# Will this change to a Trainium2 kernel pass its check?

The kernel runs 3 model parts in a row (persimmon, moonl, qwen317) on the 8 cores of one Trainium2 chip. It is written with Tile and Bass and kept as a source tree under src/, which a build step joins into one file. The check builds it, runs it in the instruction-level simulator with the race detector on, and compares the outputs with a reference. The source before the change passes.

## The change

~~~diff
--- a/src/persimmon/attention.py
+++ b/src/persimmon/attention.py
@@ -100,7 +100,7 @@
                     normed[ahead + 1] = ln1.rows(ctx, plan, ahead + 1)
                 if len(turned_p) > 1:
                     mix_next()
-                if i >= c.TILES - 2:
+                if i >= c.TILES - 3:
                     warm.pe(ctx, 1, plan.w_o[0][:, 0, :], 0)
         while waiting or turned_p:
             if waiting:
~~~

## Review

The diff makes the warm.pe call in src/persimmon/attention.py fire one iteration earlier. This read is to find what the file holds ahead of the loop around it.

~~~text
$ cat -n src/persimmon/attention.py | sed -n '1,80p'
1	from concourse import mybir
2	from src.common import evac, order, softmax, turn, warm
3	from src.common.arena import Banks
4	from src.common.types import BF, CORES, F32, P
5	from src.persimmon import config as c
6	from src.persimmon import heads, ln1, loads, qkv
7	BEHIND, AHEAD = 2, 2
8	def scores(ctx, plan, i, h, ring):
9	    nc, n = ctx.nc, 128 * (i + 1)
10	    s = ring.next([P, max(n, 512)], F32)
11	    for a in range(0, n, 512):
12	        b = min(a + 512, n)
13	        nc.tensor.matmul(s[:, a:b], plan.qT[:, h, 128 * i : 128 * i + 128], plan.kT[:, h // 2, a:b], start=True, stop=b < n)
14	    nc.tensor.matmul(s[:, n - 128 : n], ctx.const.ident[:], ctx.const.mask[:], start=False, stop=True)
15	    return s
16	def turn_p(ctx, i, p, ps_t):
17	    ps, pT = ps_t.next([P, c.TILES, P], BF), ctx.tile("pT", [P, c.TILES, P], BF)
18	    turn.blocks(ctx, ps, p, 0, i + 1)
19	    evac.copy(ctx, pT[:, : i + 1, :], ps[:, : i + 1, :], on="act")
20	    return pT
21	def mix(ctx, plan, i, heads, out):
22	    for k in range(i + 1):
23	        for h, pT in heads:
24	            lo = 64 * (h % 2)
25	            ctx.nc.tensor.matmul(out[lo : lo + 64, :], plan.v[:, k, 64 * h : 64 * h + 64], pT[:, k, :], start=k == 0, stop=k == i)
26	def run(ctx, plan, begin_next):
27	    nc = ctx.nc
28	    plan.qT, plan.kT = ctx.tile("qT", [P, c.MY_HEADS, c.TOKENS], BF), ctx.tile("kT", [P, c.PAIRS, c.TOKENS], BF)
29	    nc.vector.memset(plan.qT[:], 0.0)
30	    plan.v = ctx.tile("v", [P, c.TILES, c.MY_COLS], BF)
31	    plan.send = ctx.tile("mix_out", [P, CORES, c.PAIRS, c.TILES, 16], BF)
32	    plan.h = ctx.tile("h", [P, c.KT, c.TOKENS], BF)
33	    ps_qk, ps_v, ps_t, ps_m = (Banks(ctx, name, [bank]) for name, bank in (("qk", 0), ("v", 1), ("turn", 6), ("mix", 7)))
34	    one_bank, two_banks, ps_ln = Banks(ctx, "s", [2, 3, 4]), Banks(ctx, "s2", [2, 4]), Banks(ctx, "ln1", [5])
35	    early, waiting, turned_p, turned, normed = Banks(ctx, "ln1", [2, 3, 4, 5]), [], [], {}, {}
36	    def turn_next():
37	        i, h, p = waiting.pop(0)
38	        turned_p.append((i, h, turn_p(ctx, i, p, ps_t)))
39	    def mix_next():
40	        (i, h, first), (_, _, second) = turned_p.pop(0), turned_p.pop(0)
41	        out = ps_m.next([P, P], F32)
42	        mix(ctx, plan, i, ((h, first), (h + 1, second)), out)
43	        evac.copy(ctx, plan.send[:, :, h // 2, i, :], out[:].rearrange("p (s j) -> p s j", j=16), on="dve")
44	    def after_quarter(project, n):
45	        if n == 1:
46	            turned[project.i] = heads.norm_and_turn(ctx, plan, project.i, project.qk)
47	        if n == 3:
48	            evac.copy(ctx, plan.v[:, project.i, :], project.v[:, 0, :], on="act")
49	    with ctx.tc.manual_schedule(engines={mybir.EngineType.PE}):
50	        normed[0] = ln1.rows(ctx, plan, 0)
51	        for half, on in enumerate(("act", "dve")):
52	            ln1.transpose(ctx, plan, 0, normed[0], half, early, on)
53	        warm.pe(ctx, 20, plan.xs[0][:, :512])
54	        ln1.share_moments(ctx, plan)
55	        ctx.const.rest(ctx, ctx.trigger)
56	        small_pieces = heads.load_tables(ctx, plan, slice(1, c.TILES), plan.moments_arrived)
57	        heads.tables(ctx, plan, slice(0, 1))
58	        order.behind(ctx, ctx.const.widen_first(), plan.own_moments, "DVE takes the moments ahead of the vectors")
59	        ctx.stream.hold(plan.moments_arrived)
60	        loads.x(ctx, plan, (2, 3, 4, 5))
61	        ctx.stream.hold(small_pieces)
62	        loads.o(ctx, plan)
63	        loads.own_rows(ctx, plan, small_pieces)
64	        ctx.const.load_later(ctx)
65	        bias_ring = Banks(ctx, "bias", [6, 7])
66	        for i in range(AHEAD):
67	            project = qkv.Project(ctx, plan, i, ps_qk, ps_v)
68	            for n in range(4):
69	                if i == 0 and n % 2 == 0:
70	                    qkv.bias_rows(ctx, plan, bias_ring, n // 2)
71	                    qkv.scale_weights(ctx, plan, n // 2)
72	                project.quarter(n)
73	                if i:
74	                    after_quarter(project, n)
75	            normed[i + 1] = ln1.rows(ctx, plan, i + 1)
76	            if i == 0:
77	                for n in range(4):
78	                    after_quarter(project, n)
79	                heads.tables(ctx, plan, slice(1, c.TILES))
80	            for half, on in enumerate(("act", "dve")):
~~~

The diff alone shows the guard going from TILES - 2 to TILES - 3. This read is to find what stands before and after the warm.pe call inside the loop.

~~~text
$ cat -n src/persimmon/attention.py | sed -n '80,150p'
80	            for half, on in enumerate(("act", "dve")):
81	                ln1.transpose(ctx, plan, i + 1, normed[i + 1], half, early, on)
82	        normed[AHEAD + 1] = ln1.rows(ctx, plan, AHEAD + 1)
83	        for i in range(c.TILES):
84	            qkv.transpose(ctx, plan, i, turned[i], ps_t)
85	            project = qkv.Project(ctx, plan, i + AHEAD, ps_qk, ps_v) if i + AHEAD < c.TILES else None
86	            for h in range(c.MY_HEADS):
87	                n, ahead = 128 * (i + 1), i + AHEAD + 1
88	                s = scores(ctx, plan, i, h, one_bank if n <= 512 else two_banks)
89	                p, one = ctx.tile("p", [P, c.TOKENS], BF), ctx.tile("one", [P, 4], F32)
90	                softmax.rows(ctx, p[:, :n], s[:, :n], one, nc.vector)
91	                waiting.append((i, h, p))
92	                if len(waiting) > BEHIND:
93	                    turn_next()
94	                if project:
95	                    project.quarter(h)
96	                    after_quarter(project, h)
97	                if h < 2 and ahead < c.TILES:
98	                    ln1.transpose(ctx, plan, ahead, normed[ahead], h, ps_ln, "act")
99	                if h == 2 and ahead + 1 < c.TILES:
100	                    normed[ahead + 1] = ln1.rows(ctx, plan, ahead + 1)
101	                if len(turned_p) > 1:
102	                    mix_next()
103	                if i >= c.TILES - 2:
104	                    warm.pe(ctx, 1, plan.w_o[0][:, 0, :], 0)
105	        while waiting or turned_p:
106	            if waiting:
107	                turn_next()
108	            if len(turned_p) > 1:
109	                mix_next()
110	        for begin in begin_next:
111	            begin()
112	        warm.pe(ctx, 4, plan.w_o[0][:, 0, :])
~~~

Line 2 of attention.py imports warm from src.common. This read is to find which bank the fourth argument 0 names, and how many matmuls warm.pe issues.

~~~text
$ cat -n src/common/warm.py | sed -n '1,30p'
1	from src.common.arena import Banks
2	from src.common.types import F32, P
3	BANK = 7
4	def pe(ctx, count, values, bank=BANK):
5	    ps = Banks(ctx, "warm", [bank]).next([P, 512], F32)
6	    for _ in range(count):
7	        ctx.nc.tensor.matmul(ps[:], ctx.const.ident[:], values, start=True, stop=True)
~~~

warm.pe takes a fresh tile of bank 0 and writes it with start=True; attention.py line 33 gives ps_qk bank 0 too. This read is to find how Banks.next places a tile.

~~~text
$ cat -n src/common/arena.py | sed -n '1,80p'
1	from contextlib import ExitStack
2	from src.common.places import PLACES, SBUF_KB
3	KB = 1024
4	BANK = 2 * KB
5	SIZE = {"bfloat16": 2, "float32": 4}
6	class Arena:
7	    def __init__(self, tc):
8	        self.stack, self.count, self.turns = ExitStack(), 0, {}
9	        self.sb = self.stack.enter_context(tc.sbuf_pool(name="arena", bufs=1))
10	        self.ps = self.stack.enter_context(tc.psum_pool(name="banks", bufs=1))
11	    def _tag(self, name):
12	        self.count += 1
13	        return f"{name}_{self.count}"
14	    def tile(self, name, shape, dtype):
15	        size, *slots = PLACES[name]
16	        turn = self.turns[name] = self.turns.get(name, -1) + 1
17	        offset, need = int(slots[turn % len(slots)] * KB), SIZE[dtype.name]
18	        for n in shape[1:]:
19	            need *= n
20	        assert need <= size * KB and offset + need <= SBUF_KB * KB and offset % 32 == 0, (name, need, size, offset)
21	        return self.sb.tile(shape, dtype, name=name, tag=self._tag(name), offset=offset)
22	    def bank(self, name, shape, dtype, bank):
23	        return self.ps.tile(shape, dtype, name=name, tag=self._tag(name), offset=bank * BANK)
24	    def close(self):
25	        self.stack.close()
26	class Banks:
27	    def __init__(self, ctx, name, banks):
28	        self.mem, self.name, self.banks, self.turn = ctx.mem, name, list(banks), 0
29	    def next(self, shape, dtype):
30	        bank = self.banks[self.turn % len(self.banks)]
31	        self.turn += 1
32	        return self.mem.bank(self.name, shape, dtype, bank)
~~~

Line 85 of attention.py makes a Project whenever i + AHEAD is below TILES, and AHEAD is 2, so i = TILES - 3 still has one. This read is to find when its qk and v tiles are taken and written.

~~~text
$ cat -n src/persimmon/qkv.py | sed -n '1,70p'
1	from src.common import evac, order, turn
2	from src.common.types import BF, F32, P
3	from src.persimmon import config as c
4	PARTS = ((0, 2), (2, 3))
5	def scale_weights(ctx, plan, part):
6	    lo, hi = PARTS[part]
7	    if part == 0:
8	        plan.w_qkv = ctx.tile("w_qkv", [P, 3, c.KT, c.MY_COLS], BF)
9	    for k in range(c.KT):
10	        mul = ctx.nc.vector.tensor_scalar_mul(plan.w_qkv[:, lo:hi, k, :], plan.w_in[part][:, :, k, :], ctx.const.col("persimmon_g_a", k))
11	        order.behind(ctx, mul, plan.own_moments, "DVE takes the own moments first")
12	def bias_rows(ctx, plan, ring, part):
13	    nc, (lo, hi) = ctx.nc, PARTS[part]
14	    if part == 0:
15	        plan.b_col = ctx.tile("b_col", [P, c.KT, 32], BF)
16	        nc.vector.memset(plan.b_col[:], 0.0)
17	        order.behind(ctx, nc.vector.tensor_copy(plan.b_col[:, :, 0:1], ctx.const.raw_cols("persimmon_b_a", c.KT).unsqueeze(2)),
18	                     plan.last_norm, "DVE takes the first tile first")
19	        plan.bias = ctx.tile("bias", [P, 3, c.MY_COLS], BF)
20	    ps = ring.next([P, hi - lo, c.MY_COLS], F32)
21	    for k in range(c.KT):
22	        g = k % 4
23	        nc.tensor.matmul(ps[32 * g : 32 * g + 32], plan.b_col[:, k, :], plan.w_in[part][:, :, k, :], start=k < 4,
24	                         stop=g > 0 and k >= c.KT - 4)
25	    nc.tensor.matmul(ps[0:32], ctx.const.ident[0:1, 0:32], plan.b_qkv[:, lo:hi], start=False, stop=True)
26	    evac.copy(ctx, plan.bias[:, lo:hi, :], ps[:])
27	class Project:
28	    def __init__(self, ctx, plan, i, ps_qk, ps_v):
29	        self.ctx, self.plan, self.i = ctx, plan, i
30	        self.qk, self.v = ps_qk.next([P, 2, c.MY_COLS], F32), ps_v.next([P, 1, c.MY_COLS], F32)
31	    def quarter(self, n):
32	        nc, plan, i = self.ctx.nc, self.plan, self.i
33	        out, lo, hi = ((self.qk, 0, 2), (self.v, 2, 3))[n // 2]
34	        for k in range(8 * (n % 2), 8 * (n % 2) + 8):
35	            nc.tensor.matmul(out[:], plan.h[:, k, 128 * i : 128 * i + 128], plan.w_qkv[:, lo:hi, k, :], start=k == 0, stop=False)
36	        if n % 2:
37	            nc.tensor.matmul(out[:], self.ctx.const.ones[:], plan.bias[:, lo:hi, :], start=False, stop=True)
38	def transpose(ctx, plan, i, rows, ps_t):
39	    ps, cols = ps_t.next([P, 4, P], BF), slice(128 * i, 128 * i + 128)
40	    turn.blocks(ctx, ps, rows, 0, 4)
41	    evac.copy(ctx, plan.kT[:, :, cols], ps[:, 2:4, :], on="act")
42	    for par, on in enumerate(("act", "dve")):
43	        half = slice(64 * par, 64 * par + 64)
44	        evac.copy(ctx, plan.qT[half, par::2, cols], ps[half, 0:2, :], on=on)
~~~

TILES and MY_HEADS bound the loops at lines 83 and 86 of attention.py, which imports them from src/persimmon/config.py. This read is to find their values.

~~~text
$ cat -n src/persimmon/config.py | sed -n '1,30p'
1	from src.common.types import CORES, OWN
2	TOKENS, WIDTH, HEADS, HEAD, HIDDEN = 768, 2048, 32, 64, 8192
3	ROT = 16
4	EPS = 1e-5
5	SCALE = 0.125
6	TILES = TOKENS // 128
7	KT = WIDTH // 128
8	MY_HEADS = HEADS // CORES
9	PAIRS = MY_HEADS // 2
10	MY_COLS = MY_HEADS * HEAD
11	MY_TOKENS = TILES * OWN
12	MY_HIDDEN = HIDDEN // CORES
13	HT = MY_HIDDEN // 128
14	EIGHT = ("core_a", "core_b", "hbm")
15	SHARDS = {
16	    "persimmon_w_q": (None, EIGHT), "persimmon_w_k": (None, EIGHT), "persimmon_w_v": (None, EIGHT),
17	    "persimmon_b_q": (EIGHT,), "persimmon_b_k": (EIGHT,), "persimmon_b_v": (EIGHT,),
18	    "persimmon_w_up": (None, EIGHT), "persimmon_b_up": (EIGHT,), "persimmon_w_down": (EIGHT, None),
19	}
20	def moments_tile(core):
21	    return core * 3 // 4
~~~

TILES is 768 // 128 = 6 and MY_HEADS 32 // 8 = 4, so i = 3 has Project 5 on bank 0. Hazards: the warm tile inside the open qk sum; a PE wait cycle; w_o[0] not yet arrived. This search is to find what docs/ says of a tile placed over a live tile and of release in a pool.

~~~text
$ grep -rnE 'overlap|releas|manual_schedule' docs
(library or docs, not printed)
~~~

The warm matmul reads plan.w_o[0], and arena.py places tiles by src/common/places.py. This read is to find which tiles share the kilobytes of w_o, so that the wait ahead of the w_o[0] load can be weighed.

~~~text
$ cat -n src/common/places.py | sed -n '1,60p'
1	SBUF_KB = 207.5
2	W, A = 16.5, 145.0
3	def _const(byte, size):
4	    return (size / 1024, byte / 1024)
5	CONST = {
6	    "ident": _const(0, 256), "mask": _const(256, 256), "ones": _const(512, 256), "pick": _const(768, 32),
7	    "vec": _const(800, 480), "eps": (32 / 1024, 1280 / 1024, 1312 / 1024), "own16": _const(1344, 32), "own": _const(1376, 192),
8	    "source": _const(9248, 96), "vec_rows": _const(1632, 256), "vec_raw": _const(1888, 256), "pick_i": _const(2848, 1152),
9	    "stats": (160 / 1024, *((2144 + 160 * i) / 1024 for i in range(4))),
10	    "rows": _const(4000, 4096),
11	    "x_own": _const(8096, 4096),
12	    "q_raw": _const(8096, 1024), "own_row": _const(9120, 64), "head": _const(9184, 32), "head_block": _const(9216, 32),
13	    "table": _const(12192, 3072), "swing": _const(15264, 1536),
14	    "m_turn_k": _const(12192, 512), "m_turn_q": _const(12704, 512), "m_cs": _const(13216, 256),
15	    "q_table": _const(13472, 2048), "of_batch": _const(15520, 1024),
16	}
17	PERSIMMON = {
18	    "w_qk_in": (16, W + 24), "w_v_in": (8, W + 40), "w_qkv": (24, W),
19	    "w_o": (16, *(W + 24 + 16 * a for a in range(4))),
20	    "w_up": (16, *(W + 88.5 + 16 * m for m in range(2))),
21	    "w_down": (8, W, W + 8, W + 16, W + 120.5),
22	    "h": (24, A), "b_qkv": (1.5, A + 59.5), "bias": (1.5, W + 124.5), "moments": (1 / 32, A + 56.5), "first_moments": (1 / 32, A + 56.625, A + 56.6875), "all_moments": (1 / 4, A + 56.75), "x_mine": (4, A + 47), "b_col": (1, A + 57),
23	    "x": (4, *(W + 88.5 + 4 * i for i in range(6))), "n1": (4, *(W + 112.5 + 4 * i for i in range(3))),
24	    "qT": (6, A + 24), "kT": (3, A + 30), "v": (3, A + 33), "sq": (2, A + 36), "qn": (2, A + 38, A + 40), "turned": (1, A + 42, A + 43),
25	    "tmp": (2, A + 44), "p": (1.5, A + 47, A + 48.5, A + 50), "pT": (1.5, A + 51.5, A + 53, A + 54.5),
26	    "one": (1 / 32, *(A + 56 + i / 32 for i in range(16))), "mix_out": (3, A + 56.5), "mix_in": (3, A + 59.5),
27	    "cs": (0.5, A + 46), "gains": (0.5, A + 46.5),
28	    "x1": (8, A + 24), "n2": (4, A + 32), "h2": (3, A + 36), "h2_all": (9, A, A + 3, A + 9, A + 15),
29	    "hid": (12, A + 39), "relu": (1.5, A + 51, A + 52.5, A + 54), "y0": (4, A + 51),
30	    "part": (6, A + 56, A + 32), "arrived": (6, *(A + 6 * a for a in range(4))),
31	}
32	MOONL = {
33	    "m_w_q": (54, W + 24), "m_w_kv": (10.5, W + 78),
34	    "m_w_lift": (18, W + 88.5), "m_w_kT": (9, W + 106.5),
35	    "m_w_o": (12, W, W + 12, A + 39),
36	    "m_w_gu": (24, W + 24), "m_w_down": (12, W + 48),
37	    "m_n1": (3, W + 115.5), "m_h": (2, W + 118.5), "m_lat_own": (1, W + 120.5), "m_lat": (5, A), "m_latT": (5, A + 5),
38	    "m_qT": (2, A + 10), "m_rot": (1.5, A + 12), "m_t1": (3, A + 13.5), "m_t2": (3, W + 121.5), "m_rotT": (1, W + 124.5),
39	    "m_qL": (5.75, A + 32), "m_p": (1.25, A + 56, A + 57.25, A + 58.5), "m_pT": (2, A + 18, A + 20), "m_mixL": (5.75, A + 24),
40	    "m_mixT": (2, A + 30), "m_one": (1 / 32, *(A + 55 + i / 32 for i in range(16))), "m_sq": (1, A + 38),
41	    "m_x3": (6, A + 32), "m_n3": (3, A + 39), "m_h3": (2, A + 42), "m_h3_all": (7.5, W + 88.5, W + 91, W + 96),
42	    "m_hid": (5, A + 44), "m_th": (1.25, A + 10, A + 11.25), "m_gate": (1.25, A + 12.5, A + 13.75),
43	    "m_part": (3, A + 55, A + 58, W + 103.5, W + 88.5), "m_arrived": (3, A, A + 3, A + 6, A + 16, A + 19), "m_y1": (3, W + 116),
44	}
45	QWEN = {
46	    "k_past": (4, A + 10, W + 106.5, W + 84, W + 110.5), "v_past": (16, W),
47	    "q_kT": (8, W + 16, A + 24), "q_w_qkv": (16, W + 60), "q_w_o": (8, W + 76),
48	    "q_sums": (1 / 32, A + 61), "q_sq": (1, A + 22.5), "q_n": (4, W + 119), "q_hT_own": (0.5, W + 123), "q_hT": (4, W + 24),
49	    "q_h": (4, W + 31), "q_part": (1, W + 35), "q_arrived": (8, W + 36), "q_y2": (1, W + 44), "q_one": (0.125, W + 45),
50	    "q_qk": (1, W + 45.125), "q_u": (1, W + 46.125), "q_t": (1, W + 28), "q_sq2": (1, W + 29), "q_qkv": (0.75, W + 30),
51	    "q_qm": (1, A + 10), "q_p": (1, A + 11), "q_pT": (1, A + 12), "q_dot": (0.5, A + 13), "q_fresh": (0.0625, A + 13.5),
52	    "q_mix": (0.1875, A + 13.625),
53	}
54	PLACES = CONST | PERSIMMON | MOONL | QWEN
~~~

Line 62 of attention.py calls loads.o. This read is to find how w_o[0] is loaded.

~~~text
$ cat -n src/persimmon/loads.py | sed -n '1,60p'
1	import concourse.bass as bass
2	from src.common import order
3	from src.common.stream import small
4	from src.common.types import BF, OWN, P
5	from src.persimmon import config as c
6	def x(ctx, plan, tiles):
7	    for i in tiles:
8	        plan.xs[i] = ctx.tile("x", [P, c.WIDTH], BF)
9	        ctx.stream.load(plan.xs[i], (plan.xs[i][:], ctx.ins["persimmon_x"][128 * i : 128 * i + 128, :]))
10	def mine(ctx, plan):
11	    pid = ctx.nc.scalar.partition_id()
12	    plan.x_mine = ctx.tile("x_mine", [P, c.WIDTH], BF)
13	    small(ctx, plan.x_mine[:], ctx.ins["persimmon_x"][bass.ds(c.moments_tile(pid) * P, P), :])
14	def own_rows(ctx, plan, behind):
15	    pid = ctx.nc.gpsimd.partition_id()
16	    plan.x = ctx.tile("x_own", [c.MY_TOKENS, c.WIDTH], BF)
17	    for i in range(c.TILES):
18	        dma = small(ctx, plan.x[OWN * i : OWN * i + OWN, :], ctx.ins["persimmon_x"][bass.ds(pid * OWN + 128 * i, OWN), :], "gpsimd")
19	        order.after(ctx, dma, behind, "what comes earlier goes first")
20	def qkv(ctx, plan):
21	    plan.w_in = []
22	    for names in ("qk", "v"):
23	        w = ctx.tile(f"w_{names}_in", [P, len(names), c.KT, c.MY_COLS], BF)
24	        ctx.stream.load(w, *((w[:, n], ctx.ins[f"persimmon_w_{name}"].rearrange("(p k) c -> p k c", p=P)) for n, name in enumerate(names)))
25	        plan.w_in.append(w)
26	def biases(ctx, plan):
27	    plan.rows = ctx.tile("rows", [96, c.WIDTH], BF)
28	    plan.b_qkv = ctx.tile("b_qkv", [1, 3, c.MY_COLS], BF)
29	    for n, name in enumerate("qkv"):
30	        small(ctx, plan.b_qkv[:, n, :], ctx.ins[f"persimmon_b_{name}"].unsqueeze(0), "gpsimd")
31	    small(ctx, plan.rows[32:33, :], ctx.ins["persimmon_b_o"].unsqueeze(0), "gpsimd")
32	    small(ctx, plan.rows[64:65, :], ctx.ins["persimmon_b_down"].unsqueeze(0), "gpsimd")
33	def columns(ctx, weight, name, shape, count, order):
34	    tiles = []
35	    for a in range(count):
36	        tile, width = ctx.tile(name, shape, BF), shape[-1]
37	        ctx.stream.rows(tile, ctx.ins[weight][:, width * a : width * a + width], order=order)
38	        tiles.append(tile)
39	    return tiles
40	def o(ctx, plan):
41	    plan.w_o = columns(ctx, "persimmon_w_o", "w_o", [P, c.KT, 512], 4, "(k p) c -> p k c")
42	def up(ctx, plan):
43	    plan.w_up = columns(ctx, "persimmon_w_up", "w_up", [P, c.KT, 512], 2, "(p k) c -> p k c")
44	def down(ctx, plan):
45	    plan.w_down = columns(ctx, "persimmon_w_down", "w_down", [P, c.HT, 512], 4, "(k p) c -> p k c")
~~~

The docs grep pointed to 02-tile.md line 48. places.py puts w_o[0] on the bytes of w_qk_in, clear of w_qkv. This read asks what an overlapping tile's first write waits for and what later use of the old tile does.

~~~text
$ cat -n docs/trainium-docs/programming-models/02-tile.md | sed -n '30,105p'
(library or docs, not printed)
~~~

For tiles placed by offset, 02-tile.md says that the first write of one is held until the tiles written before it on the same bytes have been used for the last time. This search is to find what the docs say of deadlocks from a tile used after a newer tile on its slot.

~~~text
$ grep -rnE '[Dd]eadlock' docs/trainium-docs/programming-models
(library or docs, not printed)
~~~

The docs grep pointed to 02-tile.md line 206, in a passage on written order and pool slots. This read asks whether that written order binds an engine named in manual_schedule(engines=...) such as PE at attention.py line 49.

~~~text
$ cat -n docs/trainium-docs/programming-models/02-tile.md | sed -n '188,215p'
(library or docs, not printed)
~~~

The docs passage showed that under the default scheduler a listed engine keeps its written order inside the region, and that the compile stops if an instruction needs a slot which only a later one on its engine frees. src/persimmon/qkv.py lines 10 and 23 read w_in after the w_o load is traced, so later uses of an old tile count. Does the check stop on bank 0 at i = 3, h = 0?

## Verdict

1. TILES is 768 // 128 = 6 (config.py line 6). The change starts warm.pe at i = 3 instead of i = 4 in src/persimmon/attention.py.
2. At i = 4 and 5, line 85 makes no Project, since 4 + 2 = 6. At i = 3 it makes Project 5, whose qk tile is on bank 0 (line 33; qkv.py line 30).
3. Bank 0, main risk: at h = 0, quarter(0) writes k = 0 to 7 into qk with stop=False. warm.py line 5 then takes a new tile on bank 0 (offset bank * BANK, arena.py line 23). quarter(1) at h = 1 still writes qk.
4. By the documented rule, the warm tile's first write waits for the last use of qk. That use does not come before quarter(1), and line 49 holds PE to its written order, so quarter(1) stands behind the warm matmul. The waits form a cycle. An overwrite of the open sum would need the wait to be absent. The trace order of uses does not save it: w_o[0] is taken at line 62, before qkv.py lines 10 and 23 read w_in on its bytes.
5. w_o[0] data: its place W + 24 to W + 40 is clear of w_qkv (W to W + 24). The exchange wait ahead of its load was not traced, so that part stays open with little weight.
6. Result: the build likely finds the cycle and refuses the kernel.

Forecast: deadlock.

## The check

~~~text
tile_stack_persimmon_moonl_qwen317.py: 45 modules, 1609 lines
E   concourse.bass_interp.DeadlockException: Deadlock detected!
E   Tile w_down_1446 (needed by I-4991, InstRemoteWaitInc from src/common/stream.py:14) is waiting for a slot of tag 'w_down_266' of pool 'arena' (bufs=1); live tiles on the bytes of that tag's free slots: w_qkv_366.
E   Tile w_down_1451 (needed by I-4996, InstRemoteWaitInc from src/common/stream.py:14) is waiting for a slot of tag 'w_down_267' of pool 'arena' (bufs=1); live tiles on the bytes of that tag's free slots: w_qkv_366.
E   Tile w_down_1456 (needed by I-5001, InstRemoteWaitInc from src/common/stream.py:14) is waiting for a slot of tag 'w_down_268' of pool 'arena' (bufs=1); live tiles on the bytes of that tag's free slots: w_qkv_366.
E   Tile w_down_1461 (needed by I-5006, InstRemoteWaitInc from src/common/stream.py:14) is waiting for a slot of tag 'w_down_269' of pool 'arena' (bufs=1); live tiles on the bytes of that tag's free slots: bias_346.
E   Tile warm_1047 (needed by I-1048, InstMatmult from src/common/warm.py:7) is waiting for a slot of tag 'warm_174' of pool 'banks' (bufs=1); live tiles on the bytes of that tag's free slots: qk_1022.
E   If tiles on the same bytes must be live at the same time, give one of them other bytes, for example with offset= or a larger ring window.
Core 0 deadlocked waiting for tile slot w_down_1446 (space=SB, bytes=1048576, tag=Some("w_down_266_arena_95")) in I-4991
Core 0 deadlocked waiting for tile slot w_down_1451 (space=SB, bytes=1048576, tag=Some("w_down_267_arena_95")) in I-4996
Core 0 deadlocked waiting for tile slot w_down_1456 (space=SB, bytes=1048576, tag=Some("w_down_268_arena_95")) in I-5001
Core 0 deadlocked waiting for tile slot w_down_1461 (space=SB, bytes=1048576, tag=Some("w_down_269_arena_95")) in I-5006
Core 0 deadlocked waiting for tile slot warm_1047 (space=PSUM, bytes=262144, tag=Some("warm_174_banks_98")) in I-1048
(cores stuck: [0]; every core's waits and its program are in check.log)
1 failed
~~~

## Finding the cause

The check stopped at warm_1047 waiting on the bytes of live qk_1022, as traced. A bank that is idle at i = 3 would keep the added work without the wait. This read asks how ln1.transpose uses and frees its tile on bank 5, the ps_ln ring.

~~~text
$ cat -n src/persimmon/ln1.py | sed -n '1,60p'
1	from src.common import evac, exchange, norms, order, turn
2	from src.common.types import ALU, BF, CORES, F32, P
3	from src.persimmon import config as c
4	LOCAL = 2
5	SLOTS = [next(core for core in range(CORES) if c.moments_tile(core) == i) for i in range(c.TILES)]
6	def moments(ctx, x, out, behind=None):
7	    n, st = x.shape[0], ctx.tile("stats", [P, 40], F32)
8	    per, mv = st[:, 0:24].rearrange("p (a b) -> p a b", b=6), st[:n, 24:26]
9	    for op in norms.moments(ctx, [x[:, 512 * k : 512 * k + 512] for k in range(4)], n, per, mv):
10	        if behind is not None:
11	            order.behind(ctx, op, behind, "DVE takes the first tile first")
12	    last = ctx.nc.vector.tensor_copy(out[:, 0:1], mv[:, 0:1])
13	    norms.inverse_root(ctx, out[:, 1:2], mv[:, 1:2], c.EPS)
14	    return last
15	def share_moments(ctx, plan):
16	    own = ctx.tile("moments", [P, 8], F32)
17	    ctx.nc.vector.memset(own[:], 0.0)
18	    plan.own_moments = moments(ctx, plan.x_mine, own, plan.last_norm)
19	    plan.moments = ctx.tile("all_moments", [P, CORES, 8], F32)
20	    plan.moments_arrived = exchange.gather(ctx, "moments", plan.moments[:], own[:])
21	def rows(ctx, plan, i):
22	    n = ctx.tile("n1", [P, c.WIDTH], BF)
23	    if i < LOCAL:
24	        m = ctx.tile("first_moments", [P, 2], F32)
25	        moments(ctx, plan.xs[i], m, plan.own_moments if i else None)
26	    else:
27	        m = plan.moments[:, SLOTS[i], :]
28	    plan.last_norm = ctx.nc.vector.tensor_scalar(n[:], plan.xs[i][:], m[:, 0:1], m[:, 1:2], ALU.subtract, ALU.mult)
29	    return n
30	def transpose(ctx, plan, i, n, half, ring, on):
31	    ps = ring.next([P, 8, P], BF)
32	    turn.blocks(ctx, ps, n, 8 * half, 8, c.KT)
33	    evac.copy(ctx, plan.h[:, 8 * half : 8 * half + 8, 128 * i : 128 * i + 128], ps[:], on=on)
~~~

attention.py line 97 stops ln1.transpose once ahead reaches 6, which is i = 3. This read asks whether src/schedule.py takes bank 5 around the attention.

~~~text
$ cat -n src/schedule.py | sed -n '45,118p'
45	    finish = down.run(ctx, plan, lambda a: moonl_begins(ctx, plan, after, a), lambda a: load_ahead(ctx, plan, after, a))
46	    ctx.stage()
47	    return finish, later
48	def load_ahead(ctx, before, plan, a):
49	    if a:
50	        ctx.stream.hold(before.sent[a])
51	        m_loads.o(ctx, plan, a - 1)
52	    if a == 1:
53	        m_loads.turn_lift(ctx, plan)
54	def moonl_begins(ctx, before, plan, a):
55	    plan.y0 = before.y
56	    if a < latent.CHUNKS:
57	        latent.squares(ctx, plan, a)
58	    if a == latent.CHUNKS - 1:
59	        latent.norm(ctx, plan)
60	def moonl(ctx, plan, after, finish_before):
61	    latent.turn_own(ctx, plan)
62	    latent.project(ctx, plan)
63	    with ctx.tc.manual_schedule(engines={mybir.EngineType.PE}):
64	        query.run(ctx, plan, lambda: latent.turn_all(ctx, plan))
65	        finish_before()
66	    ctx.stream.hold(plan.lat_arrived)
67	    keys = [q_loads.keys(ctx, quarter) for quarter in range(4)]
68	    m_loads.mlp(ctx, plan)
69	    q_loads.weights(ctx, after)
70	    m_attention.run(ctx, plan)
71	    m_attention.lift(ctx, plan)
72	    ctx.stage()
73	    m_oproj.run(ctx, plan)
74	    ctx.stage()
75	    ring = Banks(ctx, "kT", [2, 3])
76	    for quarter in (0, 1):
77	        q_loads.turn_keys(ctx, after, quarter, keys[quarter], ring)
78	    ctx.stage()
79	    q_loads.gain(ctx, after)
80	    ctx.stream.hold(plan.hg_arrived)
81	    q_loads.values(ctx, after)
82	    m_up.run(ctx, plan)
83	    exchange.publish(ctx, "0", 0, plan.y0, [(0, p.TILES)], plan.hg_arrived)
84	    ctx.stage()
85	    return lambda: [q_loads.turn_keys(ctx, after, quarter, keys[quarter], Banks(ctx, "kT", [5, 7])) for quarter in (2, 3)]
86	def moonl_ends_and_qwen(ctx, before, plan, turn_keys):
87	    ctx.const.log_and_exp(ctx)
88	    m_down.begin(ctx, before)
89	    with ctx.tc.manual_schedule(engines=ENGINES):
90	        m_down.tile(ctx, before, m_down.FIRST)
91	        m_down.send(ctx, before, "m_first", (m_down.FIRST,))
92	        m_down.tile(ctx, before, 0)
93	        m_down.collect(ctx, before, (m_down.FIRST,), before.sums, lambda a: take.squares(ctx, plan, before.y, a))
94	        take.normed(ctx, plan, before.y)
95	        m_down.tile(ctx, before, 1)
96	        take.send(ctx, plan)
97	        m_down.tile(ctx, before, 2)
98	        m_down.tile(ctx, before, 3)
99	        m_down.send(ctx, before, "m_down", (0, 1, 2, 3), ctx.trigger)
100	        turn_keys()
101	        out.begin(ctx, plan, before.y)
102	        take.copies(ctx, plan)
103	        ps = q_heads.project(ctx, plan)
104	        q_heads.norm_and_turn(ctx, plan, ps)
105	        m_down.collect(ctx, before, (0, 1), before.last_sums)
106	        exchange.publish(ctx, "1_a", 1, before.y, [(0, 2), (4, 5)])
107	        m_down.collect(ctx, before, (2, 3), before.last_sums)
108	        s = q_attention.scores(ctx, plan)
109	        q_attention.softmax(ctx, plan, s)
110	        q_attention.mix(ctx, plan)
111	        out.send(ctx, plan)
112	        exchange.publish(ctx, "1_b", 1, before.y, [(2, 4)])
113	        warm.pe(ctx, 6, plan.w_o[:, 0, :512])
114	        out.store(ctx, plan)
115	def run(ctx):
116	    first, second = Persimmon(), Moonl()
117	    finish, third = persimmon(ctx, first, second)
118	    turn_keys = moonl(ctx, second, third, finish)
~~~

The printed check output names qk_1022 and warm_1047 beside four w_down tiles. This search of check.log asks which of its lines name warm_1047, qk_1022 or I-1048.

~~~text
$ grep -rnE 'warm_1047|qk_1022|I-1048\b' check.log
2:Core 0, ins I-1050, InstMatmult from src/persimmon/attention.py:13 deadlocked waiting for instruction I-1048, InstMatmult from src/common/warm.py:7 to start in instruction I-1050
57:Core 0, ins I-1097, InstMatmult from src/common/warm.py:7 deadlocked waiting for instruction I-1048, InstMatmult from src/common/warm.py:7 to start in instruction I-1097
834:Core 0, ins I-1466, InstTileBarrier from src/common/ctx.py:13 deadlocked waiting for instruction I-1048, InstMatmult from src/common/warm.py:7 to start in instruction I-1466
1240:Core 0, ins I-1547, InstTileBarrier from src/common/ctx.py:13 deadlocked waiting for instruction I-1048, InstMatmult from src/common/warm.py:7 to start in instruction I-1547
2021:Core 0, ins I-2046, InstTileBarrier from src/common/ctx.py:13 deadlocked waiting for instruction I-1048, InstMatmult from src/common/warm.py:7 to start in instruction I-2046
3726:Core 0, ins I-2583, InstTileBarrier from src/common/ctx.py:13 deadlocked waiting for instruction I-1048, InstMatmult from src/common/warm.py:7 to start in instruction I-2583
8321:Core 0, ins I-3274, InstTileBarrier from src/common/ctx.py:13 deadlocked waiting for instruction I-1048, InstMatmult from src/common/warm.py:7 to start in instruction I-3274
9975:Core 0, ins I-3383, InstTileBarrier from src/common/ctx.py:13 deadlocked waiting for instruction I-1048, InstMatmult from src/common/warm.py:7 to start in instruction I-3383
11628:Core 0, ins I-3426, InstTileBarrier from src/common/ctx.py:13 deadlocked waiting for instruction I-1048, InstMatmult from src/common/warm.py:7 to start in instruction I-3426
13282:Core 0, ins I-3932, InstTileBarrier from src/common/ctx.py:13 deadlocked waiting for instruction I-1048, InstMatmult from src/common/warm.py:7 to start in instruction I-3932
16478:Core 0, ins I-4919, BassTilePoolBoundary (release boundary of pool banks) from src/common/arena.py:25 deadlocked waiting for instruction I-1048, InstMatmult from src/common/warm.py:7 to complete in instruction I-4919
18825:Core 0, ins I-4920, BassTilePoolBoundary (release boundary of pool arena) from src/common/arena.py:25 deadlocked waiting for instruction I-1048, InstMatmult from src/common/warm.py:7 to complete in instruction I-4920
19879:Core 0, ins I-5340, BassTileRelease from test_sim_stack_persimmon_moonl_qwen317.py::865 deadlocked waiting for instruction I-1048, InstMatmult from src/common/warm.py:7 to complete in instruction I-5340
20529:Core 0, ins I-5378, BassTileRelease from test_sim_stack_persimmon_moonl_qwen317.py::865 deadlocked waiting for instruction I-1048, InstMatmult from src/common/warm.py:7 to complete in instruction I-5378
20603:Core 0, ins I-5513, BassTileRelease from test_sim_stack_persimmon_moonl_qwen317.py::865 deadlocked waiting for instruction I-1048, InstMatmult from src/common/warm.py:7 to complete in instruction I-5513
[cut]
~~~

The check output has warm_1047 waiting on the bytes of qk_1022, and the lines listed from check.log wait for I-1048, its matmul. ln1.transpose evacuates its bank 5 tile at once (ln1.py lines 31 to 33) and has its last call at i = 2, since ahead = 6 at i = 3; the one_bank ring holds 2, 3 and 4. The read lines of schedule.py show no bank 5 ring in this loop. Does the check pass with bank 5 at i = 3?

The message names warm_1047 (src/common/warm.py line 7) waiting on the bytes of qk_1022, bank 0. At i = 3 Project 5 is alive, because 3 + AHEAD = 5 is below TILES = 6. At h = 0 quarter(0) opens the qk sum; then the warm tile of bank 0 needs qk released. The release follows quarter(1) and the reads in norm_and_turn at h = 1, and PE in manual_schedule keeps the warm matmul ahead of quarter(1). check.log line 2 shows I-1050, the next scores matmul (attention.py line 13), waiting for I-1048 to start. The w_down and boundary waits likely follow from this one. The changed guard, c.TILES - 3 in place of c.TILES - 2 at line 103, set it off.

~~~diff
--- a/src/persimmon/attention.py
+++ b/src/persimmon/attention.py
@@ -101,7 +101,7 @@
                 if len(turned_p) > 1:
                     mix_next()
                 if i >= c.TILES - 3:
-                    warm.pe(ctx, 1, plan.w_o[0][:, 0, :], 0)
+                    warm.pe(ctx, 1, plan.w_o[0][:, 0, :], 5 if project else 0)
         while waiting or turned_p:
             if waiting:
                 turn_next()
~~~

The check likely passes. At i = 3 the four warm matmuls go to bank 5, whose last ln1 tile was taken at i = 2 and which scores takes again at i = 4 through two_banks. PE writes both in written order, and bank 0 is left to Project 5.

~~~text
tile_stack_persimmon_moonl_qwen317.py: 45 modules, 1609 lines
Relative error of output 0 in the simulator: 3.826e-03
Relative error of output 1 in the simulator: 5.262e-03
Relative error of output 2 in the simulator: 5.652e-03
1 passed
~~~

## Why

In src/persimmon/attention.py the changed guard started warm.pe at i = 3, where Project 5 holds the qk tile on bank 0. At h = 0, quarter(0) opened the qk sum; the warm tile on bank 0 then needed qk released, while quarter(1) and the reads in norm_and_turn came at h = 1. PE is listed in manual_schedule, so the warm matmul stood ahead of quarter(1). Tile's scheduler stopped the build with warm_1047 waiting on the bytes of live qk_1022. The patch changed just the bank, to 5 while a Project exists, and the check passed. No run varied the PE order.

In these runs, a warm matmul on bank 0 written between two quarters of a live qk tile stopped the build, whereas bank 0 in iterations without a Project, and bank 5 at i = 3, held.

Read before the verdict: src/persimmon/attention.py:1-80, src/persimmon/attention.py:80-150, src/common/warm.py:1-30, src/common/arena.py:1-80, src/persimmon/qkv.py:1-70, src/persimmon/config.py:1-30, src/common/places.py:1-60, src/persimmon/loads.py:1-60, docs/trainium-docs/programming-models/02-tile.md:30-105, docs/trainium-docs/programming-models/02-tile.md:188-215.
